# Will this change to a Trainium2 kernel pass its check?

The kernel runs 3 model parts in a row (vith, stable3, phimoe) on the 8 cores of one Trainium2 chip. It is written with Tile and Bass and kept as a source tree under src/, which a build step joins into one file. The check builds it, runs it in the instruction-level simulator with the race detector on, and compares the outputs with a reference. The source before the change passes.

## The change

~~~diff
--- a/src/common/sections.py
+++ b/src/common/sections.py
@@ -11,10 +11,10 @@
     ).split(),
     "second": (
         "eye low lowT sel eps st mv rcp y0 row3 rows4 w3 hn w_o3 cs sn P3a0 P3a1 P3b0 P3b1 part3 y1 qkT3 qk3 v3 mix3 inbox3 "
-        "mT3 rot turn h hall res slot places backs "
+        "mT3 rot turn h hall res "
     ).split(),
     "third": (
-        "eye sel colf y0 slot pick w_gate0 w_gate1 w_gate1b w_upm inbox3 w_dn_b w_dn_a0 w_dn_a1 hall y1b hid_rows sg hid4 hxT yx backs "
+        "eye sel colf y0 slot places pick w_gate0 w_gate1 w_gate1b w_upm inbox3 w_dn_b w_dn_a0 w_dn_a1 hall y1b hid_rows sg hid4 hxT yx backs "
         "res inbox4 y2 "
     ).split(),
 }
--- a/src/phimoe/order.py
+++ b/src/phimoe/order.py
@@ -1,5 +1,5 @@
 from src.common import warm
-from src.phimoe import experts, finish, load
+from src.phimoe import experts, finish, load, route
 from src.stable3 import finish as stable3_finish
 def first_pass(k, a, d, y1b):
     load.late(k)
@@ -11,13 +11,14 @@
     stable3_finish.send_tile(k, 0, y1b, a)
     d = experts.units(k, d)
     a, d = experts.down(k, a, d, lambda *x: finish.send_experts(k, *x))
+    d = route.backs(k, d)
     a = stable3_finish.fold_tile(k, 1, a)
     stable3_finish.send_tile(k, 1, y1b, a)
     return a, d
 def some(k):
     return k.t.w_upm[:, 0].rearrange("p b n -> p (b n)")[:, :512]
 def output(k, a, d, y2):
-    warm.keep_d(k, d, some(k), 8)
+    warm.keep_d(k, d, some(k), 6)
     for h in range(2):
         for i in range(2):
             d = finish.combine(k, h, i, d)
--- a/src/stable3/order.py
+++ b/src/stable3/order.py
@@ -4,7 +4,6 @@
 from src.phimoe import finish as phimoe_finish
 from src.phimoe import load as phimoe_load
 from src.phimoe import norm as phimoe_norm
-from src.phimoe import route
 from src.stable3 import attend, finish, out_proj, qkv
 from src.vith import finish as vith_finish
 from src.vith import order as vith_order
@@ -26,6 +25,8 @@
     u = t + 1
     def also(place, a, d):
         return extra[place](a, d) if place in extra else (a, d)
+    def idle(d):
+        warm.keep_d(k, d, k.t.w3[:, 9].rearrange("p s c -> p (s c)")[:, :512], 1)
     a = rows = qkv.project(k, "qk", t, a)
     qkv.rotate(k, t, rows)
     d = qkv.project(k, "v", t, d, by=k.dve)
@@ -46,11 +47,14 @@
         phimoe_norm.give_credit(k, a)
         k.w3_read = a
     a, d = also("v_u", a, d)
+    idle(d)
     a = weighed = weights(k, t, a, lifted)
+    idle(d)
     a = cols = qkv.columns(k, u, a)
     a, d = also("weights", a, d)
     d = mixed = attend.values(k, t, d, weighed)
     a, d = also("values", a, d)
+    idle(d)
     d = attend.row_max(k, u, 0, d, cols)
     a = flipped = out_proj.flip_mix(k, t, a, mixed)
     d = scored = attend.row_max(k, u, 1, d, cols)
@@ -66,6 +70,7 @@
     a, d = chunk(k, t, 3, a, d, flipped, 0)
     a = flipped = out_proj.flip_mix(k, u, a, mixed)
     a, d = also("last", a, d)
+    idle(d)
     for c in range(4):
         a, d = chunk(k, u, c, a, d, flipped, c % 2)
         if t == 0 and c == 0:
@@ -105,11 +110,9 @@
     def rows_out(a, d):
         finish.send_rows(k, y1)
         return a, d
-    def backs(a, d):
-        return a, route.backs(k, d)
     def norm(a, d):
         phimoe_norm.root(k, 9, rows[0])
         phimoe_norm.send(k, 9)
         return a, d
-    return pair(k, 2, a, d, v=fold_low, qk=fold_high, v_u=rows_out, weights=norm, last=backs)
+    return pair(k, 2, a, d, v=fold_low, qk=fold_high, v_u=rows_out, weights=norm)
 
~~~

## Review

The diff moves the tile places from the tile list "second" to "third", drops slot and backs from "second" ("third" already names both), and moves the call route.backs into src/phimoe/order.py. Where in src/ are slot, places and backs allocated, written and read?

~~~text
$ grep -rnE '\b(slot|places|backs)\b' src
src/stable3/order.py:108:    def backs(a, d):
src/stable3/order.py:109:        return a, route.backs(k, d)
src/stable3/order.py:114:    return pair(k, 2, a, d, v=fold_low, qk=fold_high, v_u=rows_out, weights=norm, last=backs)
src/stable3/finish.py:7:    slot = ring[n % 2]
src/stable3/finish.py:11:    sums(k, slot, T.inbox3, 1280 * h, 320, last=False)
src/stable3/finish.py:13:        op = pe.matmul(slot[chunk(c), 0, :320], T.eye[:96, rows], T.y0[:, 320 * c : 320 * c + 320], start=False, stop=True)
src/stable3/finish.py:18:        op = copy(T.y1[rows, lo : lo + 320], slot[chunk(c), 0, :320])
src/stable3/finish.py:22:    s, T, pe, act, slot = k.s, k.t, k.pe, k.act, k.pa[a % 2]
src/stable3/finish.py:27:            out, lo = slot[chunk(c), h, :320], 320 * c
src/stable3/finish.py:32:    act.copy(T.y1b[:, i], slot[:, :, :320]).then_inc(s.a_free, 1)
src/stable3/weights.py:23:    s, T, pe, act, slot = k.s, k.t, k.pe, k.act, k.pa[a % 2]
src/stable3/weights.py:31:            op = pe.matmul(slot[rows, b, :480], T.bcol[:, n, :], T.raw3[:, :, n // 10, n % 10, b * 160 : b * 160 + 160], start=n < 4, stop=n >= 16)
src/stable3/weights.py:34:    act.copy(T.row3[:], slot[:, :, :480]).then_inc(s.a_free, 1)
src/stable3/qkv.py:29:    slot, parts = ring[n % 2], {"qk": (0, 1), "v": (2,)}[part]
src/stable3/qkv.py:37:            pe.matmul(slot[:, u, :320], tokens, T.w3[:, j, x], start=j == 0, stop=False)
src/stable3/qkv.py:41:        op = pe.matmul(slot[:, u, :320], T.rows4[:], T.row3[:, :, x * 160 : x * 160 + 160], start=False, stop=True)
src/stable3/qkv.py:45:    heads = slot[:, : len(parts), :320].rearrange("p s (h e) -> p s h e", e=80)
src/common/flip.py:2:def blocks(slot, n, width):
src/common/flip.py:3:    return slot[:, 0, : n * width // 2].bitcast(BF).rearrange("p (n w) -> p n w", n=n)
src/common/sections.py:5:        "bcol rows4 angles raw3 w3 tmp3 alln hn w_o3 gates gates_f chosen chosen_b count route pick pick_g place_b slot places gates_all "
src/common/sections.py:14:        "mT3 rot turn h hall res slot places backs "
src/common/sections.py:17:        "eye sel colf y0 slot pick w_gate0 w_gate1 w_gate1b w_upm inbox3 w_dn_b w_dn_a0 w_dn_a1 hall y1b hid_rows sg hid4 hxT yx backs "
src/common/fold.py:4:def sums(k, slot, inbox, lo, width, last=True, sel=None):
src/common/fold.py:9:            op = k.pe.matmul(slot[chunk(c), 0, :width], sel[:, i, :], inbox[:, i, cols], start=i == 0, stop=i == 1 and last)
src/common/fold.py:12:    s, pe, dve, slot = k.s, k.pe, k.dve, k.pd[d % 2]
src/common/fold.py:15:    sums(k, slot, inbox, lo, width, sel=sel).then_inc(s.d_full, 1)
src/common/fold.py:18:        op = dve.tensor_tensor(out(c), slot[chunk(c), 0, :width], add(c), OP.add)
src/vith/norm2.py:52:    for lo, banks, width, move, eng, free, full, n, slot in (
src/vith/norm2.py:59:                op = pe.matmul(slot[:, b, x * 128 : x * 128 + 128], T.h2r[:, i, lo + b * width + x :: 10], T.eye[:], start=True, stop=True)
src/vith/norm2.py:62:        moved = slot[:, :banks, : width * 128].rearrange("p b (x n) -> p b x n", n=128)
src/vith/order.py:12:    slot, free = arena.deep(k, a + 1)
src/vith/order.py:15:        k.pe.matmul(slot[:, 0, :], k.t.eye[:], k.t.xs[:, 0, :512], start=True, stop=True)
src/vith/order.py:192:            d = route.places(k, d)
src/vith/embed.py:23:    slot, free = deep(k, a)
src/vith/embed.py:26:        op = flip(k, blocks(slot[:, u : u + 1], 5, 128), normed(k, t), ROWS, range(5 * u, 5 * u + 5), 10)
src/vith/embed.py:30:        op = act.copy(k.t.hT[:, 5 * u : 5 * u + 5, t * 128 : t * 128 + 128], blocks(slot[:, u : u + 1], 5, 128))
src/vith/qkv.py:7:    slot, free = ring(k, a)
src/vith/qkv.py:8:    out = slot[:, 0, : 160 * len(part)]
src/vith/qkv.py:24:    slot, free = deep(k, a)
src/vith/qkv.py:25:    out = blocks(slot, 4, 128)
(96 lines in all)
~~~

The grep showed slot, places and backs in the lists of src/common/sections.py, and route.places called at src/vith/order.py:192; its output stopped at 40 of 96 lines, so it did not show the accesses in route. What do the lines of src/phimoe/route.py read and write for these three tiles?

~~~text
$ cat -n src/phimoe/route.py | sed -n '22,101p'
22	    pe.matmul(ps[:, 2:4], T.one_all[:], first, start=False, stop=True)
23	    for i in range(2):
24	        pe.matmul(ps[:, 72:88], T.one_all[:], T.chosen_all[:, i], start=i == 0, stop=i == 1)
25	    pe.matmul(ps[:, 8:72], T.one_all[:], T.upper[:, :64], start=True, stop=True)
26	    pe.matmul(ps[:, 96:112], T.upper[:], T.chosen_all[:, 0], start=True, stop=True)
27	    pe.matmul(ps[:, 112:128], T.upper[:], T.chosen_all[:, 1], start=True, stop=False)
28	    pe.matmul(ps[:, 112:128], T.one_all[:], T.chosen_all[:, 0], start=False, stop=True)
29	    for x in range(2):
30	        op = pe.matmul(ps[64 * x : 64 * x + 64, 128:129], T.upper[:, :SLOTS], T.one_all[:, :1], start=True, stop=True)
31	    op.then_inc(s.d_full, 1)
32	    dve.wait_ge(s.d_full, d + 1)
33	    dve.tensor_scalar(T.slot[:, :1], ps[:, 128:129], 1.0, None, OP.add)
34	    dve.scalar_tensor_tensor(T.place_b[:], ps[:, 96:128].rearrange("p (i x) -> p i x", i=2), 1.0, T.chosen_all[:], OP.add, OP.mult)
35	    dve.tensor_copy(T.route[:, :4], ps[:, :4])
36	    dve.tensor_reduce(T.count[:], ps[:, 72:88], AX.X, OP.max).then_inc(s.gate, 1)
37	    dve.tensor_copy(T.route[:, 8:], ps[:, 8:72]).then_inc(s.d_free, 1)
38	    dve.wait_ge(s.d_free, d + 1)
39	    seat(k).then_inc(s.gate, 1)
40	    return d + 1
41	def seat(k):
42	    T, dve = k.t, k.dve
43	    row = T.route[:, 8:]
44	    for i in range(2):
45	        for x in range(2):
46	            c = slice(2 * i + x, 2 * i + x + 1)
47	            cols = slice(x * SLOTS, x * SLOTS + SLOTS)
48	            dve.tensor_scalar(T.pick[:, i, cols], row, T.route[:, c], T.chosen[:, c], OP.is_equal, OP.mult)
49	            op = dve.tensor_scalar(T.pick_g[:, i, cols], row, T.route[:, c], T.gates_f[:, c], OP.is_equal, OP.mult)
50	    return op
51	def flip_places(k, d):
52	    s, T, pe, dve = k.s, k.t, k.pe, k.dve
53	    out, gates = flipped(k.pd[d % 2])[:16].rearrange("p (i t) -> p i t", i=2), k.pd[d % 2][:, 1, :1]
54	    pe.wait_ge(s.gate, 4)
55	    pe.wait_ge(s.d_free, max(d - 1, 0))
56	    for i in range(2):
57	        pe.transpose(out[:, i, :], T.place_b[:, i, :], T.eye[:])
58	    for i in range(2):
59	        op = pe.matmul(gates, T.pick_g[:, i, :], T.one_all[:, :1], start=i == 0, stop=i == 1)
60	    op.then_inc(s.d_full, 1)
61	    dve.wait_ge(s.d_full, d + 1)
62	    dve.tensor_copy(T.slot[:, 1:], gates)
63	    dve.tensor_copy(T.places[:], out).then_inc(s.d_free, 1)
64	    return d + 1
65	def backs(k, d):
66	    s, T, pe, dve = k.s, k.t, k.pe, k.dve
67	    for r in range(0, 8, 4):
68	        slot = k.pd[d % 2]
69	        pe.wait_ge(s.d_free, max(d - 1, 0))
70	        for u in range(4):
71	            for x in range(2):
72	                expert = 2 * (r + u) + x
73	                rows = T.eye[:16, expert : expert + 1].to_broadcast([16, SLOTS])
74	                out = slot[64 * x : 64 * x + 64, u // 2, u % 2 * 256 : u % 2 * 256 + 256]
75	                op = pe.matmul(out, rows, T.places[:].rearrange("p i t -> p (i t)"), start=True, stop=True)
76	        op.then_inc(s.d_full, 1)
77	        dve.wait_ge(s.d_full, d + 1)
78	        found = T.backs[:, r : r + 4].rearrange("p (b u) t -> p b (u t)", b=2)
79	        dve.tensor_scalar(found, slot[:], T.slot[:, :1], None, OP.is_equal).then_inc(s.d_free, 1)
80	        d += 1
81	    return d
82	def flipped(slot, n=256):
83	    return slot[:, 0, : n // 2].bitcast(BF)
84	def flip_back(k, slot):
85	    out = flipped(slot).rearrange("p (i t) -> p i t", i=2)
86	    for i in range(2):
87	        op = k.pe.transpose(out[:, i, :], k.t.pick_g[:, i, :], k.t.eye[:])
88	    return op
~~~

The grep placed the tile lists in src/common/sections.py, whose names the diff edits. How is the list of each section turned into pools and addresses?

~~~text
$ grep -rnE 'sections|arena\.(section|enter|place|free|open|close)|tile_pool|alloc|release|def need|TILES' src
src/schedule.py:2:from src.common.sections import finished, marked
src/common/arena.py:25:        setattr(k.t, name, nc.alloc_sbuf_tensor_at(name, list(shape), dtype, offset=BASE + offset))
src/common/arena.py:26:    k.pa, k.pd = ([nc.alloc_psum_tensor(f"{r}{i}", [128, 2, 512], mybir.dt.float32) for i in range(2)] for r in ("pa", "pd"))
src/common/sections.py:1:TILES = {
src/common/sections.py:22:    return [getattr(k.t, n)[:] for n in TILES[name]] + [p[:] for p in k.pa + k.pd]
src/common/kernel.py:9:    k.s = SimpleNamespace(**{n: tc.alloc_semaphore(n) for n in NAMES})
src/common/kernel.py:10:    k.s.ld = [tc.alloc_semaphore(f"ld{i}") for i in range(16)]
src/common/kernel.py:11:    arena.place(k)
src/vith/config.py:1:KT, TILES = 10, 6
src/vith/order.py:10:from src.vith.config import GROUPS, HID, TILES
src/build.py:175:    def needs(a, b, seen):  # whether loading a needs b loaded first
~~~

Lines 65-81 of src/phimoe/route.py showed backs reading T.places, T.eye and T.slot and writing T.backs, and src/common/arena.py:25 places tiles at fixed offsets. How are places, slot, backs and the tiles of the expert section given their offsets?

~~~text
$ cat -n src/common/arena.py | sed -n '1,60p'
1	from concourse import mybir
2	from src.common.consts import TENSORS as CONSTS
3	from src.phimoe.plan import TENSORS as PHIMOE
4	from src.stable3.plan import TENSORS as STABLE3
5	from src.vith.plan import TENSORS as VITH
6	BASE, END = 16640, 229344
7	TABLE = {**CONSTS, **VITH, **STABLE3, **PHIMOE}
8	def size(shape, dtype):
9	    n = mybir.dt.size(dtype)
10	    for d in shape[1:]:
11	        n *= d
12	    return n
13	def check_plan():
14	    rows = [(o, o + size(sh, dt), a, b, n) for n, (o, sh, dt, a, b) in TABLE.items()]
15	    for i, (lo, hi, a, b, n) in enumerate(rows):
16	        assert lo % 32 == 0 and BASE + hi <= END, (n, lo, hi)
17	        for lo2, hi2, a2, b2, m in rows[:i]:
18	            assert hi <= lo2 or hi2 <= lo or b < a2 or b2 < a, f"{n} {lo}-{hi} phases {a}-{b} and {m} {lo2}-{hi2} phases {a2}-{b2}"
19	def place(k):
20	    check_plan()
21	    nc = k.nc
22	    k.close.enter_context(nc.sbuf_tensor("arena", [128, END - BASE], mybir.dt.uint8))
23	    k.t = type("Tensors", (), {})()
24	    for name, (offset, shape, dtype, _, _) in TABLE.items():
25	        setattr(k.t, name, nc.alloc_sbuf_tensor_at(name, list(shape), dtype, offset=BASE + offset))
26	    k.pa, k.pd = ([nc.alloc_psum_tensor(f"{r}{i}", [128, 2, 512], mybir.dt.float32) for i in range(2)] for r in ("pa", "pd"))
27	def deep(k, a):
28	    return (k.pa[0], k.pd[0], k.pa[1], k.pd[1])[a % 4], max(a - 3, 0)
~~~

The search for pools showed that src/common/sections.py:22 turns a list into whole tiles and that src/schedule.py:2 imports finished and marked from it. Where are those two used, and where is each section begun and ended?

~~~text
$ grep -rnE 'finished|marked|sections|critical|def held|@' src
src/schedule.py:2:from src.common.sections import finished, marked
src/schedule.py:27:    with tc.tile_critical(name="vith", done=done):
src/schedule.py:32:        done |= marked(k, "vith", s.mark_v)
src/schedule.py:35:    with tc.tile_critical(name="first", done=done):
src/schedule.py:37:        done |= marked(k, "first", s.mark_f)
src/schedule.py:41:    with tc.tile_critical(name="second", done=done):
src/schedule.py:43:        done |= marked(k, "second", s.mark_s)
src/schedule.py:48:    with tc.tile_critical(name="third", done=done):
src/schedule.py:52:        done |= finished(k, "third", a, d)
src/common/sections.py:23:def marked(k, name, mark):
src/common/sections.py:26:def finished(k, name, a, d):
~~~

src/common/arena.py:1-25 showed fixed offsets with a phase range per tile, checked by check_plan, taken in part from src/phimoe/plan.py. What offsets and phases do slot, places, backs and their neighbours have there?

~~~text
$ cat -n src/phimoe/plan.py | sed -n '1,80p'
1	from concourse import mybir
2	from src.common.types import BF, F32
3	from src.phimoe.config import PIECES
4	TENSORS = {
5	    "gates": (8352, (128, 2, 2), BF, 0, 8),
6	    "gates_all": (8896, (128, 2, 16), BF, 0, 8),
7	    "chosen_all": (8960, (128, 2, 16), BF, 4, 8),
8	    "gates_f": (11808, (128, 4), F32, 4, 8),
9	    "chosen": (11840, (128, 4), F32, 4, 8),
10	    "chosen_b": (11872, (128, 4), BF, 4, 8),
11	    "count": (11904, (128, 1), mybir.dt.int32, 4, 8),
12	    "route": (11936, (128, 72), F32, 4, 8),
13	    "pick": (12224, (128, 2, 128), BF, 4, 8),
14	    "pick_g": (12736, (128, 2, 128), BF, 4, 8),
15	    "place_b": (13248, (128, 2, 16), BF, 4, 8),
16	    "slot": (13312, (128, 2), F32, 4, 9),
17	    "places": (14144, (16, 2, 128), BF, 4, 9),
18	    "w_gate0": (75776, (128, 16, 448), BF, 3, 8),
19	    "w_gate1": (90112, (128, 12, 448), BF, 3, 8),
20	    "w_gate1b": (100864, (128, 4, 448), BF, 4, 8),
21	    "w_upm": (104448, (128, 2, 16, 448), BF, 4, 8),
22	    "w_dn_b": (62720, (128, 3, 2048), BF, 7, 8),
23	    "w_dn_a0": (190336, (128, 2, 2048), BF, 7, 8),
24	    "w_dn_a1": (39936, (128, 2, 2048), BF, 8, 8),
25	    "h": (58624, (64, 2048), BF, 7, 7),
26	    "hall": (31744, (128, 2, 2048), BF, 8, 8),
27	    "hid_rows": (4768, (128, 512), BF, 8, 8),
28	    "sg": (48128, (128, 448), F32, 8, 8),
29	    "hid4": (29696, (128, 4, 128), BF, 8, 8),
30	    "hxT": (25600, (128, 16, 128), BF, 8, 8),
31	    "yx": (16384, (128, 2048), BF, 8, 9),
32	    "backs": (50944, (128, 8, 256), BF, 7, 9),
33	    "inbox4": (200576, (128, 2, 8, 128), BF, 8, 9),
34	    "res": (177152, (128, 2, 256), BF, 7, 9),
35	    "y2": (199552, (128, 2, 2, 128), BF, 8, 9),
36	    "part4": (133120, (128, 2, 2048), BF, 8, 9),
37	    "yx2": (141312, (128, 2048), BF, 8, 9),
38	    "extra": (145408, (128, 2048), BF, 8, 9),
39	    "back2": (149504, (128, 256), BF, 8, 9),
40	}
41	EARLY = ["g_p", "b_p", "gates", "gates_all"]
42	FIRST = [f"gate0{i}" for i in range(PIECES)] + [f"gate1{i}" for i in range(PIECES - 2)]
43	MIDDLE = [f"gate1{i}" for i in range(PIECES - 2, PIECES)] + [f"up{x}{i}" for i in range(PIECES // 2 - 1) for x in range(2)]
44	MIDDLE_B = [f"up{x}{i}" for i in range(PIECES // 2 - 1, PIECES) for x in range(2)]
45	LATE_A0 = ["dn00", "dn01"]
46	LATE_B = [f"dn1{j}" for j in range(3)]
47	LATE_A1 = ["dn020", "dn021", "dn03", "dn13"]
~~~

The grep put the section blocks at src/schedule.py:27-52, with done extended by marked and finished; the use of the lists was not shown in full. In what order do the sections run, and which marks join them?

~~~text
$ cat -n src/schedule.py | sed -n '1,60p'
1	from src.common.exchange import SENT, TO_FIRST
2	from src.common.sections import finished, marked
3	from src.common.types import BF
4	from src.phimoe import further
5	from src.phimoe import order as phimoe
6	from src.stable3 import order as stable3
7	from src.vith import order as vith
8	def settle(k):
9	    s, pool = k.s, k.pool
10	    vith_sends = (s.t_mix, 2), (s.t_h20, 1), (s.t_h2, 3), (s.t_n, 2), (s.t_p0, 2), (s.t_p1, 2), (s.t_p2, 2)
11	    other_sends = (s.t_q0, 4), (s.t_q1, 4), (s.t_h, 1), (s.t_m, 2), (s.t_y, 10), (s.t_cr, 4), (s.hello, 1)
12	    for sem, n in vith_sends + other_sends:
13	        pool.wait_ge(sem, SENT * n)
14	def store(k, out, src):
15	    k.nc.sync.dma_start(out=out, in_=src, cond=k.pid == 0)
16	def store_rows(k, out, rows, c):
17	    store(k, *(x.rearrange("(a b c) n -> b a (c n)", b=16, c=c) for x in (out, rows[:, :])))
18	def store_group(k, out, u, rows, c):
19	    store_rows(k, out[256 * u : 256 * u + 256, :], rows, c)
20	    k.tc.no_sync_barrier()
21	def run(k):
22	    tc, nc, s, outs = k.tc, k.nc, k.s, k.outs
23	    y0 = [nc.dram_tensor(f"y0_{u}", [256, 1280], BF) for u in range(3)]
24	    y1 = [nc.dram_tensor(f"y1_{g}", [n, 2560], BF) for g, n in enumerate((256, 128, 128))]
25	    y2 = [nc.dram_tensor(f"y2_{h}", [256, 1024], BF) for h in range(2)]
26	    done = {(s.r_y01, TO_FIRST): [y0[1][:, :]]}
27	    with tc.tile_critical(name="vith", done=done):
28	        a, d = vith.front(k)
29	        a, d = vith.attention(k, a, d)
30	        a, d = vith.owner(k, a, d)
31	        a, d = vith.mlp_groups(k, a, d, y0)
32	        done |= marked(k, "vith", s.mark_v)
33	    store_group(k, outs[0], 1, y0[1], 4)
34	    done = {(s.r_y00, TO_FIRST): [y0[0][:, :]], (s.r_y02, TO_FIRST): [y0[2][:, :]]}
35	    with tc.tile_critical(name="first", done=done):
36	        a, d = stable3.first(k, a, d, y0)
37	        done |= marked(k, "first", s.mark_f)
38	    for u in (2, 0):
39	        store_group(k, outs[0], u, y0[u], 4)
40	    done = {(s.r_y10, TO_FIRST): [y1[0][:, :]]}
41	    with tc.tile_critical(name="second", done=done):
42	        a, d = stable3.second(k, a, d, y1[0])
43	        done |= marked(k, "second", s.mark_s)
44	    store_group(k, outs[1], 0, y1[0], 2)
45	    done = {(s.r_y20, TO_FIRST): [y2[0][:, :]], (s.r_y21, TO_FIRST): [y2[1][:, :]]}
46	    done |= {(s.r_y11, TO_FIRST): [y1[1][:, :]], (s.r_y12, TO_FIRST): [y1[2][:, :]]}
47	    done |= {(s.t_m, 2 * SENT): [y1[1][:, :]]}
48	    with tc.tile_critical(name="third", done=done):
49	        a, d = phimoe.first_pass(k, a, d, y1[1:])
50	        a, d = phimoe.output(k, a, d, y2)
51	        settle(k)
52	        done |= finished(k, "third", a, d)
53	    for i in range(2):
54	        store_rows(k, outs[1][256 + 128 * i : 384 + 128 * i, :], y1[1 + i], 2)
55	    halves = [outs[2][:, 1024 * h : 1024 * h + 1024] for h in range(2)]
56	    for h in range(2):
57	        store(k, halves[h][:, :128].rearrange("(i p) n -> p i n", i=2), k.t.y2[:, h])
58	    for h in range(2):
59	        store(k, halves[h][:, 128:], y2[h][:, 128:])
60	    (count,) = nc.values_load_multi_w_load_instructions(
~~~

src/common/arena.py:19-25 gave the tiles without any wait of their own, and the diff puts route.backs between experts.down and stable3_finish.fold_tile. What do finish.combine and the senders in src/phimoe/finish.py, the module that the diff's order file imports, read and wait for?

~~~text
$ cat -n src/phimoe/finish.py | sed -n '1,70p'
1	from src.common.exchange import GAIN, push, to_first
2	from src.common.types import OP
3	from src.phimoe.config import ROWS
4	def send_input(k):
5	    for h in range(2):
6	        dst, src = k.t.res[:, :, h * 128 : h * 128 + 128], k.t.y1[ROWS, h * 1024 : h * 1024 + 1024]
7	        push(k, dst, src, k.s.r_res, k.s.t_y, rearrange="R (i p) (S n) -> S (R p) i n", sizes={"i": 2, "S": 8})
8	def send_experts(k, h, after_a, after_d):
9	    k.pool.wait_ge(k.s.a_free, after_a)
10	    k.pool.wait_ge(k.s.d_free, after_d)
11	    src = k.t.yx[:, h * 1024 : h * 1024 + 1024]
12	    push(k, k.t.inbox4[:, h], src, (k.s.r_m, k.s.r_m2)[h], k.s.t_m, rearrange="R p (S n) -> S p R n", sizes={"S": 8})
13	def combine(k, h, i, d):
14	    s, T, pe, dve = k.s, k.t, k.pe, k.dve
15	    out = k.pd[d % 2][:, 0, :128]
16	    if i == 0:
17	        pe.wait_ge((s.r_m, s.r_m2)[h], GAIN)
18	        dve.wait_ge(s.r_res, 2 * GAIN)
19	    pe.wait_ge(s.d_free, max(d - 1, 0))
20	    for r in range(8):
21	        op = pe.matmul(out, T.backs[:, r, i * 128 : i * 128 + 128], T.inbox4[:, h, r], start=r == 0, stop=r == 7)
22	    op.then_inc(s.d_full, 1)
23	    dve.wait_ge(s.d_full, d + 1)
24	    dve.tensor_tensor(T.y2[:, h, i], out, T.res[:, i, h * 128 : h * 128 + 128], OP.add).then_inc(s.d_free, 1)
25	    return d + 1
26	def send_output(k, h, after_d, y2):
27	    k.pool.wait_ge(k.s.d_free, after_d)
28	    dst = y2[h][:, :].rearrange("(i p) (r n) -> r p i n", i=2, r=8)
29	    for rank, send in to_first(k):
30	        send(dst[rank], k.t.y2[:, h], (k.s.r_y20, k.s.r_y21)[h], k.s.t_y, own=False)
~~~

combine at src/phimoe/finish.py:19 waits d_free for d-1 and line 21 reads backs 0-7; backs at src/phimoe/route.py:66-80 advances d twice, so after the move its second release may be unwaited. Second hazard: idle reads w3. What do the lines of keep_d, w3 and w3_read say, and where is fold_tile defined?

~~~text
$ grep -rnE 'keep_d|def fold_tile|w3_read|"w3":|fold\.[a-z]+\(|def late|"eye":|wait_ge\((k\.)?s\.d_free' src
src/stable3/order.py:47:        k.w3_read = a
src/stable3/order.py:96:        k.dve.wait_ge(k.s.d_free, d)
src/stable3/plan.py:9:    "w3": (31744, (128, 10, 3, 320), BF, 2, 7),
src/stable3/finish.py:21:def fold_tile(k, i, a):
src/stable3/finish.py:36:    k.pool.wait_ge(k.s.d_free, after_d)
src/stable3/out_proj.py:7:    pe.wait_ge(s.d_free, after_d)
src/stable3/out_proj.py:45:    k.pool.wait_ge(s.d_free, after_d)
src/stable3/attend.py:24:    k.pe.wait_ge(k.s.d_free, after_d)
src/stable3/attend.py:36:    pe.wait_ge(s.d_free, max(d - 1, 0))
src/stable3/load.py:15:def late(k, after_a):
src/common/warm.py:6:def keep_d(k, d, data, count):
src/common/warm.py:7:    k.pe.wait_ge(k.s.d_free, max(d - 1, 0))
src/common/consts.py:4:    "eye": (0, (128, 128), BF, 0, 8),
src/common/fold.py:14:    pe.wait_ge(s.d_free, max(d - 1, 0))
src/common/softmax.py:8:    k.pe.wait_ge(s.d_free, max(d - 1, 0))
src/common/softmax.py:15:    k.pe.wait_ge(s.d_free, after)
src/vith/norm2.py:10:    k.dve.wait_ge(k.s.d_free, after_d)
src/vith/norm2.py:26:    pe.wait_ge(s.d_free, max(d - 1, 0))
src/vith/norm2.py:43:    k.pool.wait_ge(s.d_free, after_d)
src/vith/mlp.py:59:    k.pool.wait_ge(s.d_free, after_d)
src/vith/order.py:105:            warm.keep_d(k, d, k.t.qkT[:, 0, :512], 2)
src/vith/order.py:120:    warm.keep_d(k, d, k.t.qkT[:, 0, :512], 5)
src/vith/order.py:129:    warm.keep_d(k, d, k.t.qkT[:, 0, :512], 2)
src/vith/order.py:144:    warm.keep_d(k, d, some, 8)
src/vith/finish.py:16:    k.pool.wait_ge(k.s.d_free, after_d)
src/vith/finish.py:20:    k.pool.wait_ge(k.s.d_free, after_d)
src/vith/finish.py:28:    k.dve.wait_ge(k.s.d_free, after_d)
src/vith/finish.py:39:    k.pe.wait_ge(s.d_free, max(d - 1, 0))
src/vith/finish.py:43:    k.pool.wait_ge(s.d_free, d + 1)
src/vith/out_proj.py:16:    k.pool.wait_ge(k.s.d_free, after_d)
src/vith/out_proj.py:25:    pe.wait_ge(s.d_free, max(d - 1, 0))
src/vith/out_proj.py:36:    pe.wait_ge(s.d_free, max(d - 1, after_d))
src/vith/attend.py:21:    k.pe.wait_ge(k.s.d_free, after)
src/vith/attend.py:29:    pe.wait_ge(s.d_free, max(d - 1, 0))
src/vith/prep.py:47:    pe.wait_ge(s.d_free, max(d - 1, 0))
src/phimoe/experts.py:89:    pe.wait_ge(s.d_free, max(d - 1, 0))
src/phimoe/experts.py:97:    k.pe.wait_ge(s.d_free, d)
src/phimoe/experts.py:104:    k.pe.wait_ge(k.s.d_free, d)
src/phimoe/route.py:8:    dve.wait_ge(s.d_free, after_d)
src/phimoe/route.py:18:    pe.wait_ge(s.d_free, max(d - 1, 0))
(51 lines in all)
~~~

keep_d waits only for d-1 (src/common/warm.py:7), so it does not close the backs hazard; w3 starts at 31744 with w3_read set at src/stable3/order.py:47. Where does idle stand among the d groups and give_credit?

~~~text
$ cat -n src/stable3/order.py | sed -n '12,91p'
12	    n = out_proj.project(k, i, c, (a, d)[ring], held, ring)
13	    a, d = (a, n) if ring else (n, d)
14	    if c % 2:
15	        out_proj.send(k, i, c // 2, a, d)
16	    return a, d
17	def scores(k, i, a, d, cols):
18	    for b in range(2):
19	        d = attend.row_max(k, i, b, d, cols)
20	    return d
21	def weights(k, i, a, lifted):
22	    for b in range(2):
23	        a = attend.weights(k, i, b, a, lifted)
24	    return a
25	def pair(k, t, a, d, **extra):
26	    u = t + 1
27	    def also(place, a, d):
28	        return extra[place](a, d) if place in extra else (a, d)
29	    a = rows = qkv.project(k, "qk", t, a)
30	    qkv.rotate(k, t, rows)
31	    d = qkv.project(k, "v", t, d, by=k.dve)
32	    d = also("v", a, d)[1]
33	    qkv.project(k, "qk", u, a + 1, range(5))
34	    cols = qkv.columns(k, t, a)
35	    if t == 0:
36	        warm.table(k, FN.Exp)
37	    a = rows = qkv.project(k, "qk", u, a + 1, range(5, 10))
38	    a, d = also("qk", a, d)
39	    d = scored = scores(k, t, a, d, cols)
40	    a, d = also("scores", a, d)
41	    qkv.project(k, "v", u, a, range(6))
42	    qkv.rotate(k, u, rows)
43	    d = lifted = attend.lift_tile(k, t, d, scored)
44	    a = qkv.project(k, "v", u, a, range(6, 10))
45	    if t == 2:
46	        phimoe_norm.give_credit(k, a)
47	        k.w3_read = a
48	    a, d = also("v_u", a, d)
49	    a = weighed = weights(k, t, a, lifted)
50	    a = cols = qkv.columns(k, u, a)
51	    a, d = also("weights", a, d)
52	    d = mixed = attend.values(k, t, d, weighed)
53	    a, d = also("values", a, d)
54	    d = attend.row_max(k, u, 0, d, cols)
55	    a = flipped = out_proj.flip_mix(k, t, a, mixed)
56	    d = scored = attend.row_max(k, u, 1, d, cols)
57	    a, d = also("mix", a, d)
58	    a, d = chunk(k, t, 0, a, d, flipped, 0)
59	    d = lifted = attend.lift_tile(k, u, d, scored)
60	    if t == 0:
61	        k.act.wait_ge(k.s.t_p0, 2 * SENT)
62	    a, d = chunk(k, t, 1, a, d, flipped, 1)
63	    a = weighed = weights(k, u, a, lifted)
64	    a, d = chunk(k, t, 2, a, d, flipped, 1)
65	    d = mixed = attend.values(k, u, d, weighed)
66	    a, d = chunk(k, t, 3, a, d, flipped, 0)
67	    a = flipped = out_proj.flip_mix(k, u, a, mixed)
68	    a, d = also("last", a, d)
69	    for c in range(4):
70	        a, d = chunk(k, u, c, a, d, flipped, c % 2)
71	        if t == 0 and c == 0:
72	            qkv.order_tokens(k, 1)
73	    return a, d
74	def first(k, a, d, y0):
75	    def second_rows(a, d):
76	        d = vith_order.fold(k, 1, d)
77	        vith_finish.norm_stats(k, 8, 1, d)
78	        return a, d
79	    def second_center(a, d):
80	        vith_finish.norm_center(k, 8, 1)
81	        return a, d
82	    def second_columns(a, d):
83	        return a, vith_finish.flip_group(k, 8, 1, d)
84	    def third_rows(a, d):
85	        return a, vith_order.fold(k, 2, d)
86	    phimoe_load.middle_b(k)
87	    a, d = pair(k, 0, a, d, v=second_rows, scores=second_center, values=second_columns, last=third_rows)
88	    phimoe_load.late_b(k, d)
89	    phimoe_load.late_a0(k)
90	    vith_finish.send_rows(k, y0, (2, 0), d)
91	    return a, d
~~~

src/phimoe/route.py:76-80 releases the second half of backs at the count d that the first combine group does not wait for. In the new order fold_tile of src/stable3/finish.py:21 stands between backs and combine: does it hold any wait on PE that covers the second dve write?

~~~text
$ cat -n src/stable3/finish.py | sed -n '1,50p'
1	from src.common.exchange import GAIN, credit, to_first
2	from src.common.fold import chunk, sums
3	from src.stable3.out_proj import arrived
4	def fold_rows(k, h, n):
5	    s, T, pe, rows = k.s, k.t, k.pe, slice(32, 64)
6	    eng, copy, free, full, ring = ((k.dve, k.dve.tensor_copy, s.d_free, s.d_full, k.pd), (k.act, k.act.copy, s.a_free, s.a_full, k.pa))[h]
7	    slot = ring[n % 2]
8	    for i in range(2):
9	        pe.wait_ge(arrived(k, i)[h], GAIN)
10	    pe.wait_ge(free, max(n - 1, 0))
11	    sums(k, slot, T.inbox3, 1280 * h, 320, last=False)
12	    for c in range(4):
13	        op = pe.matmul(slot[chunk(c), 0, :320], T.eye[:96, rows], T.y0[:, 320 * c : 320 * c + 320], start=False, stop=True)
14	    op.then_inc(full, 1)
15	    eng.wait_ge(full, n + 1)
16	    for c in range(4):
17	        lo = 1280 * h + 320 * c
18	        op = copy(T.y1[rows, lo : lo + 320], slot[chunk(c), 0, :320])
19	    op.then_inc(free, 1)
20	    return n + 1
21	def fold_tile(k, i, a):
22	    s, T, pe, act, slot = k.s, k.t, k.pe, k.act, k.pa[a % 2]
23	    pe.wait_ge(s.a_free, max(a - 1, 0))
24	    for h in range(2):
25	        pe.wait_ge(arrived(k, i)[h], 2 * GAIN)
26	        for c in range(4):
27	            out, lo = slot[chunk(c), h, :320], 320 * c
28	            pe.matmul(out, T.sel[:, i, :], T.inbox3[:, i, 1280 * h + lo : 1280 * h + lo + 320], start=True, stop=False)
29	            op = pe.matmul(out, T.eye[:96, 64:96], T.y0[:, lo : lo + 320], start=False, stop=True)
30	    op.then_inc(s.a_full, 1)
31	    act.wait_ge(s.a_full, a + 1)
32	    act.copy(T.y1b[:, i], slot[:, :, :320]).then_inc(s.a_free, 1)
33	    return a + 1
34	def give_credit(k, after_a, after_d):
35	    k.pool.wait_ge(k.s.a_free, after_a)
36	    k.pool.wait_ge(k.s.d_free, after_d)
37	    credit(k, k.s.cr2)
38	def send_rows(k, y1):
39	    dst = y1[:, :].rearrange("(i r p) n -> r i p n", i=2, r=8)
40	    for rank, send in to_first(k):
41	        send(dst[rank], k.t.y1[32:64, :], k.s.r_y10, k.s.t_y)
42	def send_tile(k, i, y1, after_a):
43	    k.pool.wait_ge(k.s.a_free, after_a)
44	    dst = y1[i][:, :].rearrange("(r p) (h c n) -> r c p h n", r=8, h=2, c=4)
45	    for rank, send in to_first(k):
46	        for c in range(4):
47	            lo = 32 * c + 16 * i
48	            send(dst[rank, c], k.t.y1b[lo : lo + 16, i], (k.s.r_y11, k.s.r_y12)[i], k.s.t_y, quarter=c)
~~~

fold_tile at src/stable3/finish.py:23-25 waits on a_free and the inbox arrivals and not on d_free, so it leaves backs uncovered; idle stands after the w3_read mark. Does keep_d hold any further wait, and into which bank does it write?

~~~text
$ cat -n src/common/warm.py | sed -n '1,30p'
1	def start(k, count):
2	    k.pe.wait_ge(k.s.cst, 2)
3	    k.pe.wait_ge(k.s.cst_d, 1)
4	    for _ in range(count):
5	        k.pe.matmul(k.pd[1][:, 0, :128], k.t.eye[:], k.t.eye[:], start=True, stop=True)
6	def keep_d(k, d, data, count):
7	    k.pe.wait_ge(k.s.d_free, max(d - 1, 0))
8	    for _ in range(count):
9	        k.pe.matmul(k.pd[d % 2][:, 0, :], k.t.eye[:], data, start=True, stop=True)
10	def table(k, fn):
11	    k.act.wait_ge(k.s.cst_d, 1)
12	    k.act.activation(k.t.mv[:, 0, 7:8], k.t.eps[:, 0:1], fn)
~~~

keep_d at src/common/warm.py:6-9 waits on d_free for d-1 alone and writes bank 0 of pd[d % 2]; it does not wait for d. The read of backs 4-7 in the first combine group stays unordered. Does the run on the changed kernel report that access?

## Verdict

1. The change moves route.backs from pair 2's last place to after experts.down, moves places between section lists, and adds idle matmuls on w3.
2. Heaviest: backs (route.py:66-80) writes T.backs in two DVE groups, counts D-2 and D-1; the second, r 4-7, raises d_free to D. It returns D. fold_tile (stable3/finish.py:23-33) and send_tile (42-43) wait on a_free and arrivals, not d_free. keep_d (warm.py:7) and combine (phimoe/finish.py:19) wait for D-1. combine(0,0) at line 21 reads backs 0-7 on PE, so the read of 4-7 has no wait on the second write. r_m (line 17) follows pushes issued ahead of backs in program order; likely it does not cover it. Before, whole expert passes with later d counts stood between. It likely fires as a race.
3. Memory: plan.py:16-17 and 32 keep slot, places and backs live to phase 9, and arena.py:13-18 rejects a byte overlap between tiles whose phase ranges meet, so by the plan no other tile shares the bytes of places and slot at the later reads.
4. idle reads w3[:, 9], bytes 31744+9*1920=49024 to 50048, in pair 2 after w3_read and give_credit. hall ends at 31744+8192=39936 and w_dn_a1 at 48128, both below. sg (48128-49920) overlaps; its writer was not read, so this is open, likely ordered through PE.
5. idle's PSUM bank: keep_d waits for d-1, the release of group d-2. Whether attend releases only after its last read was not read; open, lighter.

Forecast: data race.

## The check

~~~text
tile_stack_vith_stable3_phimoe.py: 45 modules, 1943 lines
E   concourse.bass_interp.WorkerRaceCondition: Worker process crashed during simulation: 2 (exit code 1), 5 (exit code 1)
E   Worker 2 raised bass_rust.RaceCondition: Single-core race (core 1)
E   READ(timed_kernel/backs_200) without proper synchronization with prior op WRITE(timed_kernel/backs_200) which is DVE instruction #252, but this READ is only synchronized with DVE instructions through #251.
E   Prior Instruction I-13088 : DVE TensorScalarPtr wait:S[d_full]>=76 out=[dt.bfloat16@timed_kernel/backs_200_set+1024:[[2048, 128], [1, 1024]]] in=[dt.float32@pd1_set:[[1024, 128], [1, 1024]], dt.float32@timed_kernel/slot_184_set:[[2, 128], [1, 1]]] op0=AluOpType.is_equal reverse0=False op1=AluOpType.bypass reverse1=False apply_transpose=False is_tensor_scalar_addr=False is_scalar_tensor_tensor=False is_tensor_tensor_scan=False negate_second_output=False  update:S[d_free]++1 layer=timed_kernel
E   Current Instruction I-16391 :  PE Matmult out=[dt.float32@pd0_set:[[1024, 128], [1, 128]]] in=[dt.bfloat16@timed_kernel/inbox4_201_set+512:[[2048, 128], [1, 128]], dt.bfloat16@timed_kernel/backs_200_set+1024:[[2048, 128], [1, 128]]] start_tensor_calc=False stop_tensor_calc=False tile_size=(128, 128) tile_position=(0, 0)  layer=timed_kernel
E   Prior WRITE AP: PhysicalAccessPattern(ap=[[2048, 128], [1, 1024]], offset=1024, dtype=dt.bfloat16, dynamic_ap_info=None, memref='timed_kernel/backs_200', memsetref='timed_kernel/backs_200_set', shape_register=None, bass_ap=None)
E   Current READ AP: PhysicalAccessPattern(ap=[[2048, 128], [1, 128]], offset=1024, dtype=dt.bfloat16, dynamic_ap_info=None, memref='timed_kernel/backs_200', memsetref='timed_kernel/backs_200_set', shape_register=None, bass_ap=None)
E   Shadow view of prior WRITE:2145
E   Shadow view of current READ:925
E   Prior Instruction Traceback:
E     File "test_sim_stack_vith_stable3_phimoe.py", line 1161, in test_tile_stack_vith_stable3_phimoe
E       _rtest()
E     File "test_sim_stack_vith_stable3_phimoe.py", line 867, in test_tile_stack_vith_stable3_phimoe
E       _ret = tile_stack_vith_stable3_phimoe_kernel(tc, ins, outs)
E     File "src/main.py:13, in tile_stack_vith_stable3_phimoe_kernel
E       schedule__run(common_kernel__open_kernel(tc, ins, outs))
E     File "src/schedule.py:49, in schedule__run
E       a, d = phimoe_order__first_pass(k, a, d, y1[1:])
E     File "src/phimoe/order.py:14, in phimoe_order__first_pass
E       d = phimoe_route__backs(k, d)
E     File "src/phimoe/route.py:79, in phimoe_route__backs
E       dve.tensor_scalar(found, slot[:], T.slot[:, :1], None, common_types__OP.is_equal).then_inc(s.d_free, 1)
E   Current Instruction Traceback:
E     File "test_sim_stack_vith_stable3_phimoe.py", line 1161, in test_tile_stack_vith_stable3_phimoe
E       _rtest()
E     File "test_sim_stack_vith_stable3_phimoe.py", line 867, in test_tile_stack_vith_stable3_phimoe
E       _ret = tile_stack_vith_stable3_phimoe_kernel(tc, ins, outs)
E     File "src/main.py:13, in tile_stack_vith_stable3_phimoe_kernel
E       schedule__run(common_kernel__open_kernel(tc, ins, outs))
E     File "src/schedule.py:50, in schedule__run
E       a, d = phimoe_order__output(k, a, d, y2)
E     File "src/phimoe/order.py:24, in phimoe_order__output
E       d = phimoe_finish__combine(k, h, i, d)
E     File "src/phimoe/finish.py:21, in phimoe_finish__combine
E       op = pe.matmul(out, T.backs[:, r, i * 128 : i * 128 + 128], T.inbox4[:, h, r], start=r == 0, stop=r == 7)
E   caused by RuntimeError: in instruction I-16391: OpDebugInfo(OpDebugInfoData { op_name: None, tensorizer_id: None, filename: Some("tile_stack_vith_stable3_phimoe.py"), lineno: Some(677), bass_funcname: Some("phimoe_finish__combine"), kernel_name: Some("test_tile_stack_vith_stable3_phimoe:timed_kernel"), 
E   (The other workers' errors are in this exception's `raised`, and on stderr.)
1 failed
~~~

## Finding the cause

The run reported the access: PE reads backs at element offset 1024, synchronized through DVE instruction 251 while the write is 252. Workers 2 and 5 crashed. Does check.log name any other race or tensor beside backs?

~~~text
$ grep -rnE 'without proper synchronization|Worker [0-9]+ raised|RaceCondition' check.log
34:bass_rust.RaceCondition: Single-core race (core 1)
94:bass_rust.RaceCondition: Single-core race (core 4)
150:E   concourse.bass_interp.WorkerRaceCondition: Worker process crashed during simulation: 2 (exit code 1), 5 (exit code 1)
151:E   Worker 2 raised bass_rust.RaceCondition: Single-core race (core 1)
152:E   READ(timed_kernel/backs_200) without proper synchronization with prior op WRITE(timed_kernel/backs_200) which is DVE instruction #252, but this READ is only synchronized with DVE instructions through #251.
~~~

The traceback names src/phimoe/order.py lines 14 and 24 as write and read. What stands between the two in the changed file, and which line can carry the wait?

~~~text
$ cat -n src/phimoe/order.py | sed -n '1,40p'
1	from src.common import warm
2	from src.phimoe import experts, finish, load, route
3	from src.stable3 import finish as stable3_finish
4	def first_pass(k, a, d, y1b):
5	    load.late(k)
6	    experts.clear(k)
7	    a, d = experts.gather(k, a, d)
8	    a = experts.gates(k, a, d)
9	    d = experts.hidden(k, d, a)
10	    a = stable3_finish.fold_tile(k, 0, a)
11	    stable3_finish.send_tile(k, 0, y1b, a)
12	    d = experts.units(k, d)
13	    a, d = experts.down(k, a, d, lambda *x: finish.send_experts(k, *x))
14	    d = route.backs(k, d)
15	    a = stable3_finish.fold_tile(k, 1, a)
16	    stable3_finish.send_tile(k, 1, y1b, a)
17	    return a, d
18	def some(k):
19	    return k.t.w_upm[:, 0].rearrange("p b n -> p (b n)")[:, :512]
20	def output(k, a, d, y2):
21	    warm.keep_d(k, d, some(k), 6)
22	    for h in range(2):
23	        for i in range(2):
24	            d = finish.combine(k, h, i, d)
25	        finish.send_output(k, h, d, y2)
26	    return a, d
~~~

The lines found in check.log report a race on core 1 and one on core 4; the one line that names a tensor names backs_200, in the report of worker 2 (core 1). src/phimoe/order.py:14-24 shows no wait on d_free for d between backs and combine. Does one PE wait for d after keep_d let the kernel pass?

The race detector names a PE read of backs in combine (src/phimoe/finish.py:21, element offset 1024, which is row 4 of backs with 256 elements a row) against the DVE write of the second half at src/phimoe/route.py:79. That write raises d_free to d, the value backs returns. combine at src/phimoe/finish.py:19 and keep_d at src/common/warm.py:7 wait for d-1, which covers the first half only; fold_tile waits on a_free and arrivals. The line that set it off is d = route.backs(k, d) at src/phimoe/order.py:14: with no d group between it and combine, nothing makes PE wait for the second release before the first combine group reads rows 4-7. A PE wait for d_free at d, placed after the warm matmuls, orders all four combine groups behind both writes.

~~~diff
--- a/src/phimoe/order.py
+++ b/src/phimoe/order.py
@@ -19,6 +19,7 @@
     return k.t.w_upm[:, 0].rearrange("p b n -> p (b n)")[:, :512]
 def output(k, a, d, y2):
     warm.keep_d(k, d, some(k), 6)
+    k.pe.wait_ge(k.s.d_free, d)
     for h in range(2):
         for i in range(2):
             d = finish.combine(k, h, i, d)
~~~

The race on backs should go away, because PE then waits for the second DVE release before its first read. The wait is met by earlier issued work, so no deadlock is expected. The kernel likely passes; the idle matmuls on w3 and their bank remain the less certain part.

~~~text
tile_stack_vith_stable3_phimoe.py: 45 modules, 1944 lines
Relative error of output 0 in the simulator: 3.501e-03
Relative error of output 1 in the simulator: 5.018e-03
Relative error of output 2 in the simulator: 6.049e-03
1 passed
~~~

## Why

The moved route.backs writes T.backs in two DVE groups (src/phimoe/route.py:66-80); the second, rows 4-7, raises d_free to the d that backs returns. After the move, fold_tile makes PE wait on a_free and arrivals, and keep_d and the first combine group wait on d_free for d-1 only. PE therefore read row 4 without an order after the second write: on core 1 the check raised RaceCondition on backs at element offset 1024, synchronized through DVE instruction 251 where the write is 252. Adding k.pe.wait_ge(k.s.d_free, d) after keep_d, with nothing else altered, made the check pass. In these versions the read failed where PE had waited on d_free only up to d-1, and held where PE waited for d or later d groups had carried the awaited count to that release or beyond.

Read before the verdict: src/phimoe/route.py:22-101, src/common/arena.py:1-60, src/phimoe/plan.py:1-80, src/schedule.py:1-60, src/phimoe/finish.py:1-70, src/stable3/order.py:12-91, src/stable3/finish.py:1-50, src/common/warm.py:1-30.
